# Will this change to a Trainium2 kernel pass its check?

The kernel runs 3 model parts in a row (gptneo, yuan, nllbd) on the 8 cores of one Trainium2 chip. It is written with Tile and Bass and kept as a source tree under src/, which a build step joins into one file. The check builds it, runs it in the instruction-level simulator with the race detector on, and compares the outputs with a reference. The source before the change passes.

## The change

~~~diff
--- a/src/schedule.py
+++ b/src/schedule.py
@@ -16,9 +16,9 @@
     keys_values = yuan_load.keys(k) + yuan_load.values(k)
     w_qk = [(*pair, None) for c in range(2) for pair in yuan_load.projection(k, c)]
     stream.feed(k, 0, load.up(k) + load.down(k))
-    stream.feed(k, yuan.KEY_LOADS[0], keys_values[:12], ahead=4)
+    stream.feed(k, yuan.KEY_LOADS, keys_values[:16], ahead=4)
     stream.feed(k, yuan.W_LOADS, w_qk, ahead=4)
-    stream.feed(k, yuan.KEY_LOADS[12], keys_values[12:])
+    stream.feed(k, yuan.VALUE_LOADS, keys_values[16:])
     stream.feed(k, nllbd.ATT_LOADS, [load for i in range(3) for load in nllbd_load.projection(k, i)])
     consts.make(k)
     k.act.wait_ge(k.sem["boot"], consts.BOOT)
@@ -34,10 +34,10 @@
     stream.batch(k, "w_v", yuan_load.projection(k, 2), k.act)
     vectors.emit(k)
     nllbd_vectors.emit(k)
-    for n in range(yuan.EARLY[0]):
+    for n in range(yuan.EARLY):
         keys.emit(k, n)
     finish.emit(k)
-    for n in range(yuan.EARLY[0], yuan.EARLY[1]):
+    for n in range(yuan.EARLY, 32):
         keys.emit(k, n)
 def yuan_layer(k):
     project.emit(k)
@@ -46,11 +46,7 @@
     consts.causal(k, nllbd.NEG)
     stream.batch(k, "w_o", yuan_load.w_o(k), k.pool)
     exchange.gather(k, k.at["y0_all"][:, :, :], k.at["y0"][:, :], "got_y0")
-    first = yuan.EARLY[1]
-    for n in range(32):
-        if first + n < 32:
-            keys.emit(k, first + n)
-        scores.emit(k, n)
+    scores.emit(k)
     soft.emit(k)
     values.emit(k)
     output.emit(k)
--- a/src/yuan/config.py
+++ b/src/yuan/config.py
@@ -2,9 +2,9 @@
 WIDTH, HEADS, DEPTH, PAST = 2048, 2, 128, 128
 COLS = WIDTH // 8
 EPS, SCALE = 1e-06, 0.088388348
-EARLY = 14, 24
-KEY_LOADS = (*range(END_LOADS, END_LOADS + 12), *range(END_LOADS + 16, END_LOADS + 20))
-W_LOADS = END_LOADS + 12
+EARLY = 14
+KEY_LOADS = END_LOADS
+W_LOADS = END_LOADS + 16
 VALUE_LOADS = END_LOADS + 20
 LAST_LOADS = END_LOADS + 36
 EIGHT = ("core_a", "core_b", "hbm")
--- a/src/yuan/keys.py
+++ b/src/yuan/keys.py
@@ -1,8 +1,8 @@
-from src.common import evac, pe
+from src.common import evac, exchange, pe
 from src.common.names import LOAD, RING
 from src.yuan import config
 def emit(k, n):
-    at, sem, i, bank = k.at, k.sem, config.KEY_LOADS[n // 2], k.bf16("keys", n % 4)
+    at, sem, i, bank = k.at, k.sem, config.KEY_LOADS + n // 2, k.bf16("keys", n % 4)
     k.pe.wait_ge(sem[f"ring{i % RING}"], LOAD * (i // RING + 1))
     if n >= 4:
         k.pe.wait_ge(sem["kt_dve" if n % 2 else "kt_act"], n // 2 - 1)
@@ -11,6 +11,8 @@
     out = at["kt"][:, n, :].rearrange("p (c r s) -> p c r s", c=8, r=8)
     tile = bank.rearrange("p (r c s) -> p c r s", c=8, r=8)
     engine, done = ((k.act, sem["kt_act"]), (k.dve, sem["kt_dve"]))[n % 2]
+    if n in (27, 28):
+        engine.wait_ge(sem["sent"], exchange.SENT)
     engine.wait_ge(sem["kt_pe"], n + 1)
     evac.copy(k, engine, out, tile).then_inc(done, 1)
 
--- a/src/yuan/scores.py
+++ b/src/yuan/scores.py
@@ -1,18 +1,18 @@
 from src.yuan import rotate
-def emit(k, n):
+def emit(k):
     at, sem = k.at, k.sem
-    if n == 0:
-        k.pe.wait_ge(sem["rot_dve"], rotate.SPREAD)
-        k.pe.wait_ge(sem["qkv_act"], 1)
-    k.pe.wait_ge(sem["kt_dve" if n % 2 else "kt_act"], n // 2 + 1)
+    k.pe.wait_ge(sem["rot_dve"], rotate.SPREAD)
+    k.pe.wait_ge(sem["qkv_act"], 1)
+    k.pe.wait_ge(sem["kt_act"], 16)
+    k.pe.wait_ge(sem["kt_dve"], 16)
     for h in range(2):
-        for f in range(4):
-            c = 2 * f + h
-            mm = k.pe.matmul(
-                k.psum["scores"][h][32 * f : 32 * f + 32, 0:128],
-                at["spread"][:, 4 * h + f, n * 32 : n * 32 + 32], at["kt"][:, n, c * 128 : c * 128 + 128],
-                start=n == 0, stop=n == 31, tile_position=(0, 32 * f),
-            )
-        if n == 31:
-            mm.then_inc(sem["sc_pe"], 1)
+        for n in range(32):
+            for f in range(4):
+                c = 2 * f + h
+                mm = k.pe.matmul(
+                    k.psum["scores"][h][32 * f : 32 * f + 32, 0:128],
+                    at["spread"][:, 4 * h + f, n * 32 : n * 32 + 32], at["kt"][:, n, c * 128 : c * 128 + 128],
+                    start=n == 0, stop=n == 31, tile_position=(0, 32 * f),
+                )
+        mm.then_inc(sem["sc_pe"], 1)
 
~~~

## Review

The change moves key transposes 24 to 31 ahead of yuan_layer, where 0 to 23 already stand, reorders the ring loads and adds a wait on the semaphore sent at n 27 and 28. The question here is in what order src/schedule.py emits the loads, the keys, the exchange and the scores.

~~~text
$ cat -n src/schedule.py | sed -n '1,80p'
1	from src.common import bias, consts, exchange, pe, stream
2	from src.common.names import ACT, BF16, DVE
3	from src.gptneo import down, finish, load, norm, up
4	from src.nllbd import attend, memory, merge, mlp, plan, project as nllbd_project
5	from src.nllbd import config as nllbd
6	from src.nllbd import finish as nllbd_finish
7	from src.nllbd import load as nllbd_load
8	from src.nllbd import norm as nllbd_norm
9	from src.nllbd import vectors as nllbd_vectors
10	from src.yuan import keys, output, project, rotate, scores, soft, values, vectors
11	from src.yuan import config as yuan
12	from src.yuan import load as yuan_load
13	def gptneo_layer(k):
14	    stream.batch(k, "rows", load.rows(k), k.act)
15	    stream.batch(k, "small", load.small(k), k.act)
16	    keys_values = yuan_load.keys(k) + yuan_load.values(k)
17	    w_qk = [(*pair, None) for c in range(2) for pair in yuan_load.projection(k, c)]
18	    stream.feed(k, 0, load.up(k) + load.down(k))
19	    stream.feed(k, yuan.KEY_LOADS[0], keys_values[:12], ahead=4)
20	    stream.feed(k, yuan.W_LOADS, w_qk, ahead=4)
21	    stream.feed(k, yuan.KEY_LOADS[12], keys_values[12:])
22	    stream.feed(k, nllbd.ATT_LOADS, [load for i in range(3) for load in nllbd_load.projection(k, i)])
23	    consts.make(k)
24	    k.act.wait_ge(k.sem["boot"], consts.BOOT)
25	    consts.table(k, ACT.Gelu_apprx_tanh)
26	    norm.emit(k)
27	    stream.batch(k, "cos", yuan_load.small(k), k.pool)
28	    stream.batch(k, "small3", nllbd_load.small(k), k.pool)
29	    load.own_columns(k)
30	    consts.later(k)
31	    up.emit(k)
32	    consts.table(k, ACT.Exp)
33	    down.emit(k)
34	    stream.batch(k, "w_v", yuan_load.projection(k, 2), k.act)
35	    vectors.emit(k)
36	    nllbd_vectors.emit(k)
37	    for n in range(yuan.EARLY[0]):
38	        keys.emit(k, n)
39	    finish.emit(k)
40	    for n in range(yuan.EARLY[0], yuan.EARLY[1]):
41	        keys.emit(k, n)
42	def yuan_layer(k):
43	    project.emit(k)
44	    rotate.emit(k)
45	    bias.make(k)
46	    consts.causal(k, nllbd.NEG)
47	    stream.batch(k, "w_o", yuan_load.w_o(k), k.pool)
48	    exchange.gather(k, k.at["y0_all"][:, :, :], k.at["y0"][:, :], "got_y0")
49	    first = yuan.EARLY[1]
50	    for n in range(32):
51	        if first + n < 32:
52	            keys.emit(k, first + n)
53	        scores.emit(k, n)
54	    soft.emit(k)
55	    values.emit(k)
56	    output.emit(k)
57	def attention(k):
58	    at, sem = k.at, k.sem
59	    stream.feed(k, nllbd.ATT_LOADS + 3, nllbd_load.attention(k))
60	    nllbd_load.own_columns(k)
61	    k.pe.wait_ge(sem["causal"], 2)
62	    nllbd_norm.emit(k, 0, at["y1_all"], "got_y1")
63	    nllbd_project.own(k)
64	    k.pe.wait_ge(sem["proj_act"], 2)
65	    k.pe.wait_ge(sem["proj_dve"], 1)
66	    attend.emit(
67	        k, 0, at["qkt"][:, 0:128], at["qkt"][:, 128:256], [at["v3"]], nllbd_vectors.own(k, "b_v"),
68	        at["mixt3"][:, :], at["mixes3"][:, :, :], "got_mix3",
69	    )
70	    memory.turn(k)
71	    pe.warm(k, 2)
72	    merge.emit(k, 0, at["mixes3"], "got_mix3")
73	    memory.keys(k)
74	    pe.warm(k, 2)
75	    k.pe.wait_ge(sem["got_x2"], exchange.ALL)
76	    memory.values(k)
77	    nllbd_norm.emit(k, 1, at["all_x2"], "got_x2")
78	    nllbd_project.cross(k)
79	    k.pe.wait_ge(sem["proj_act"], 3)
80	    k.pe.wait_ge(sem["mem_act"], 4)
~~~

The lines showed keys 0 to 13 before finish.emit, 14 to 23 after it, and 24 to 31 interleaved with scores inside yuan_layer until now. The question here is which lines of src/ use the names kt, KEY_LOADS, W_LOADS, VALUE_LOADS, LAST_LOADS, EARLY or the kt semaphores.

~~~text
$ grep -rnE 'kt_|"kt"|KEY_LOADS|W_LOADS|VALUE_LOADS|LAST_LOADS|EARLY|END_LOADS|ATT_LOADS' src
src/gptneo/config.py:8:END_LOADS = 17
src/nllbd/config.py:1:from src.yuan.config import LAST_LOADS
src/nllbd/config.py:5:ATT_LOADS = LAST_LOADS
src/nllbd/config.py:6:MEM_LOADS = LAST_LOADS + 4
src/nllbd/config.py:7:O_LOADS = LAST_LOADS + 7, LAST_LOADS + 8
src/nllbd/config.py:8:UP_LOADS = LAST_LOADS + 9
src/nllbd/config.py:9:DOWN_LOADS = LAST_LOADS + 11
src/nllbd/project.py:6:    for i in range(config.ATT_LOADS, config.ATT_LOADS + 3):
src/nllbd/project.py:23:    at, sem, i = k.at, k.sem, config.ATT_LOADS + 3
src/schedule.py:19:    stream.feed(k, yuan.KEY_LOADS[0], keys_values[:12], ahead=4)
src/schedule.py:20:    stream.feed(k, yuan.W_LOADS, w_qk, ahead=4)
src/schedule.py:21:    stream.feed(k, yuan.KEY_LOADS[12], keys_values[12:])
src/schedule.py:22:    stream.feed(k, nllbd.ATT_LOADS, [load for i in range(3) for load in nllbd_load.projection(k, i)])
src/schedule.py:37:    for n in range(yuan.EARLY[0]):
src/schedule.py:40:    for n in range(yuan.EARLY[0], yuan.EARLY[1]):
src/schedule.py:49:    first = yuan.EARLY[1]
src/schedule.py:59:    stream.feed(k, nllbd.ATT_LOADS + 3, nllbd_load.attention(k))
src/common/arena.py:18:    (B, 65536, (("kt", [128, 32, 1024], BF16),)),
src/yuan/config.py:1:from src.gptneo.config import END_LOADS
src/yuan/config.py:5:EARLY = 14, 24
src/yuan/config.py:6:KEY_LOADS = (*range(END_LOADS, END_LOADS + 12), *range(END_LOADS + 16, END_LOADS + 20))
src/yuan/config.py:7:W_LOADS = END_LOADS + 12
src/yuan/config.py:8:VALUE_LOADS = END_LOADS + 20
src/yuan/config.py:9:LAST_LOADS = END_LOADS + 36
src/yuan/values.py:9:        i = config.VALUE_LOADS + g // 2
src/yuan/project.py:20:            i = config.W_LOADS + 2 * c + t // 8
src/yuan/plan.py:3:    "kt_pe", "kt_act", "kt_dve",
src/yuan/scores.py:7:    k.pe.wait_ge(sem["kt_dve" if n % 2 else "kt_act"], n // 2 + 1)
src/yuan/scores.py:13:                at["spread"][:, 4 * h + f, n * 32 : n * 32 + 32], at["kt"][:, n, c * 128 : c * 128 + 128],
src/yuan/load.py:11:    return [(k.at["kv"][:, n : n + 2, :], past[:, n : n + 2, :], ("kt_pe", n + 2)) for n in range(0, 32, 2)]
src/yuan/keys.py:5:    at, sem, i, bank = k.at, k.sem, config.KEY_LOADS[n // 2], k.bf16("keys", n % 4)
src/yuan/keys.py:8:        k.pe.wait_ge(sem["kt_dve" if n % 2 else "kt_act"], n // 2 - 1)
src/yuan/keys.py:10:    pe.transposes(k, bank, tiles).then_inc(sem["kt_pe"], 1)
src/yuan/keys.py:11:    out = at["kt"][:, n, :].rearrange("p (c r s) -> p c r s", c=8, r=8)
src/yuan/keys.py:13:    engine, done = ((k.act, sem["kt_act"]), (k.dve, sem["kt_dve"]))[n % 2]
src/yuan/keys.py:14:    engine.wait_ge(sem["kt_pe"], n + 1)
~~~

The question here is where the semaphore sent and the count exchange.SENT are set, incremented and waited on across the whole of src/.

~~~text
$ grep -rnE '"sent"|SENT' src
src/schedule.py:88:    k.pool.wait_ge(sem["sent"], 8 * exchange.SENT)
src/schedule.py:103:    k.pool.wait_ge(sem["sent"], 11 * exchange.SENT)
src/schedule.py:110:        k.pool.wait_ge(k.sem["sent"], 5 * exchange.SENT)
src/common/semaphores.py:7:    "sent",
src/common/exchange.py:2:SENT = 16
src/common/exchange.py:4:    k.pool.remote_dma_broadcast_einops(out, src, k.sem[sem], k.sem["sent"], repeat="R p c -> S p R c")
src/common/exchange.py:6:    k.pool.remote_dma_broadcast_einops(out, src, k.sem[sem], k.sem["sent"], repeat="R (j t) c -> S (R j) t c", sizes={"t": 8})
src/common/exchange.py:8:    k.pool.remote_dma_broadcast_einops(out, src, k.sem[sem], k.sem["sent"], rearrange="R p S c -> S p R c")
~~~

Those lines showed SENT is 16, all sent increments come from broadcasts in src/common/exchange.py, and kt is a tile listed in src/common/arena.py. The question here is at which byte offsets kt lies and which other tiles share that region.

~~~text
$ cat -n src/common/arena.py | sed -n '1,80p'
1	from math import prod
2	from src.common.names import BF16, F32
3	BASE, END = 16512, 229344
4	A = BASE
5	B = A + 65536
6	D = B + 65536
7	E = D + 24576
8	LANES = (
9	    (A, 65536, (("w_up", [128, 16, 1024], BF16), ("w_down", [128, 8, 2048], BF16))),
10	    (B, 2048, (("gb3", [6, 1024], BF16),)),
11	    (B + 32768, 1024, (("gb_rows", [32, 128], BF16), ("x_own", [128, 256], BF16))),
12	    (B + 40960, 24576, (
13	        ("x", [128, 2048], BF16), ("h", [128, 2048], BF16), ("ht", [128, 16, 128], BF16), ("hidt", [128, 8, 128], BF16),
14	        ("part", [128, 8, 256], BF16), ("parts", [128, 8, 256], BF16), ("b_up", [1, 1024], BF16),
15	    )),
16	    (B + 40960, 512, (("y0sq", [128, 256], BF16),)),
17	    (A, 65536, (("kv", [128, 32, 1024], BF16),)),
18	    (B, 65536, (("kt", [128, 32, 1024], BF16),)),
19	    (D, 24576, (("w_qkv", [128, 3, 8, 512], BF16),)),
20	    (E, 8192, tuple((f"turn{i}", [128, 256], F32) for i in (1, 2, 3, 4))),
21	    (E, 8192, (
22	        ("p0", [128, 128], F32), ("p1", [128, 128], F32), ("pn", [128, 256], BF16), ("pt", [128, 256], BF16),
23	        ("pd", [128, 8, 256], BF16),
24	    )),
25	    (E, 8192, (("y1_all", [128, 16, 70], F32),)),
26	    (E + 8192, 16384, (("spread", [128, 8, 1024], BF16),)),
27	    (D, 24576, (("pick", [8, 8, 128], BF16), ("causal", [128, 128], BF16))),
28	    (E + 8192, 16384, (
29	        ("mixes3", [128, 8, 128], BF16), ("mixesc", [128, 8, 128], BF16), ("parts3", [128, 8, 128], BF16),
30	        ("all_x2", [128, 8, 70], F32), ("all_x3", [128, 8, 70], F32), ("y2_all", [128, 8, 128], BF16),
31	    )),
32	    (B, 65536, (
33	        ("w_att", [128, 4, 8, 128], BF16), ("w_o3", [128, 8, 128], BF16), ("w_co3", [128, 8, 128], BF16),
34	        ("w_up3", [128, 8, 512], BF16), ("w_down3", [128, 4, 1024], BF16),
35	    )),
36	    (A, 65536, (
37	        ("mem", [128, 3, 1024], BF16), ("memt", [128, 8, 384], BF16), ("w_ck", [128, 8, 128], BF16),
38	        ("w_cv", [128, 8, 128], BF16), ("h3", [128, 1024], BF16), ("ht3", [128, 8, 128], BF16), ("mv3", [128, 2], F32),
39	        ("rstd3", [128, 1], F32), ("qkt", [128, 256], BF16), ("qct", [128, 128], BF16), ("v3", [128, 128], BF16),
40	        ("p3", [128, 2, 384], BF16), ("inv3", [128, 2, 128], BF16), ("pt3", [128, 2, 384], BF16),
41	        ("shift3", [128, 2], F32), ("tot3", [128, 2], F32), ("mixt3", [128, 128], BF16), ("mixtc", [128, 128], BF16),
42	        ("own_x2", [128, 128], F32), ("msg_x2", [128, 70], F32), ("msg_x3", [128, 70], F32),
43	        ("own_x3", [128, 128], F32), ("x_own3", [128, 64], F32), ("hidt3", [128, 512], BF16),
44	        ("part3", [128, 8, 128], BF16), ("y2", [128, 128], BF16),
45	    )),
46	    (E + 24576, END - E - 24576, (
47	        ("ident", [128, 128], BF16), ("perm", [128, 128], BF16), ("unperm", [128, 128], BF16), ("ones", [1, 128], BF16),
48	        ("mhalf", [128, 1], F32), ("spare", [128, 1], F32), ("own8", [128, 8], F32),
49	        ("gb", [128, 32], F32), ("b_down", [1, 256], BF16), ("g_next", [1, 256], BF16), ("g_next32", [128, 2], F32),
50	        ("stats", [128, 4, 6], F32), ("mv", [128, 2], F32), ("rstd", [128, 1], F32), ("y0", [128, 256], BF16),
51	        ("msg0", [128, 129], F32), ("msgs0", [128, 8, 129], F32), ("y0_all", [128, 8, 256], BF16),
52	        ("w_o", [128, 16, 256], BF16), ("turns", [1, 192], BF16), ("cos", [128, 128], F32), ("sin", [128, 64], F32),
53	        ("ms", [128, 1], F32), ("rs", [128, 1], F32), ("rsq", [128, 1], F32), ("q16", [128, 256], BF16),
54	        ("v16", [128, 256], BF16), ("s_new", [128, 2], F32), ("p_new", [128, 2], F32), ("shift", [128, 2], F32),
55	        ("sum", [128, 2], F32), ("tot", [128, 2], F32), ("diag0", [128, 128], BF16), ("diag1", [128, 128], BF16),
56	        ("mixt", [128, 256], BF16), ("mixes", [128, 8, 256], BF16), ("y1", [128, 2, 70], F32),
57	        ("gb3f", [128, 6, 8], F32), ("own3t", [128, 6], F32), ("up3t", [128, 4], F32), ("kct", [128, 384], BF16),
58	        ("vc", [128, 384], BF16), ("own3", [6, 128], BF16), ("cols3", [3, 128], BF16), ("up3", [4, 128], BF16),
59	    )),
60	)
61	def spots():
62	    out = {}
63	    for base, room, tensors in LANES:
64	        at = base
65	        for name, shape, dtype in tensors:
66	            out[name] = (at, shape, dtype)
67	            at += -(-prod(shape[1:]) * (4 if dtype == F32 else 2) // 32) * 32
68	        assert at <= base + room, (tensors[0][0], at - base, room)
69	    return out
70	def place(nc, name, offset, shape, dtype):
71	    return nc.alloc_sbuf_tensor_at(name, shape, dtype, offset=offset)
~~~

The order in src/schedule.py places finish.emit after keys 0 to 13. The question here is which engine does what in src/gptneo/finish.py, and where its exchange is issued.

~~~text
$ cat -n src/gptneo/finish.py | sed -n '1,60p'
1	from src.common import exchange
2	from src.common.names import ACT, BF16, OP
3	def emit(k):
4	    at, sem = k.at, k.sem
5	    acc = k.psum["y0"][0][:, 0:256]
6	    k.pe.wait_ge(sem["x_own"], 16)
7	    k.pe.matmul(acc, at["perm"][:, :], at["x_own"][:, :], start=True, stop=False)
8	    k.pe.matmul(acc, at["ones"][:, :], at["b_down"][:, :], start=False, stop=False)
9	    k.pe.wait_ge(sem["got_parts"], exchange.ALL)
10	    for r in range(8):
11	        mm = k.pe.matmul(acc, at["perm"][:, :], at["parts"][:, r, :], start=False, stop=r == 7)
12	    mm.then_inc(sem["sum_pe"], 1)
13	    k.dve.wait_ge(sem["sum_pe"], 1)
14	    k.dve.tensor_copy(at["y0"][:, :], acc).then_inc(sem["sum_dve"], 1)
15	    k.act.wait_ge(sem["sum_dve"], 1)
16	    k.act.activation(
17	        at["y0sq"][:, :], at["y0"][:, :], ACT.Square, accum_out=at["msg0"][:, 128:129]
18	    ).then_inc(sem["sum_act"], 1)
19	    k.pe.wait_ge(sem["sum_dve"], 1)
20	    k.pe.wait_ge(sem["vec_dve"], 3)
21	    for i in range(2):
22	        k.pe.transpose(
23	            k.bf16("y0t")[:, i * 128 : i * 128 + 128], at["y0"][:, i::2], at["ident"][:, :]
24	        ).then_inc(sem["sum_pe"], 1)
25	    k.dve.wait_ge(sem["vec_dve"], 3)
26	    k.dve.wait_ge(sem["sum_pe"], 3)
27	    for i in range(2):
28	        k.dve.tensor_scalar(
29	            at["msg0"][:, i * 64 : i * 64 + 64].bitcast(BF16), k.bf16("y0t")[:, i * 128 : i * 128 + 128],
30	            at["g_next32"][:, i : i + 1], None, op0=OP.mult,
31	        ).then_inc(sem["sum_dve"], 1)
32	    k.pool.wait_ge(sem["sum_act"], 1)
33	    k.pool.wait_ge(sem["sum_dve"], 3)
34	    exchange.gather(k, at["msgs0"][:, :, :], at["msg0"][:, :], "got_y0t")
~~~

The lines placed kt rows over x, h, ht, hidt, part, parts and b_up, whose base is B + 40960. Three hazards stand: part overwritten while being sent, sent counted by several broadcasts, w_att loaded over kt on sc_pe. The question here is where each exchange broadcast is issued.

~~~text
$ grep -rnE 'exchange\.(gather|scatter|gather_rows)|remote_dma|trigger' src
src/gptneo/down.py:24:    exchange.scatter(k, at["parts"][:, :, :], at["part"][:, :, :], "got_parts")
src/gptneo/finish.py:34:    exchange.gather(k, at["msgs0"][:, :, :], at["msg0"][:, :], "got_y0t")
src/nllbd/mlp.py:40:    exchange.scatter(k, at["parts3"][:, :, :], at["part3"][:, :, :], "got_parts3")
src/nllbd/merge.py:27:    exchange.gather(k, at[f"all_x{u + 2}"][:, :, :], msg[:, :], f"got_x{u + 2}")
src/nllbd/finish.py:14:    exchange.gather(k, at["y2_all"][:, :, :], at["y2"][:, :], "got_y2")
src/nllbd/attend.py:44:    exchange.gather_rows(k, mixes, mixt, arrived)
src/schedule.py:48:    exchange.gather(k, k.at["y0_all"][:, :, :], k.at["y0"][:, :], "got_y0")
src/common/exchange.py:4:    k.pool.remote_dma_broadcast_einops(out, src, k.sem[sem], k.sem["sent"], repeat="R p c -> S p R c")
src/common/exchange.py:6:    k.pool.remote_dma_broadcast_einops(out, src, k.sem[sem], k.sem["sent"], repeat="R (j t) c -> S (R j) t c", sizes={"t": 8})
src/common/exchange.py:8:    k.pool.remote_dma_broadcast_einops(out, src, k.sem[sem], k.sem["sent"], rearrange="R p S c -> S p R c")
src/yuan/output.py:6:    exchange.gather(k, at["mixes"][:, :, :], at["mixt"][:, :], "got_mix")
src/yuan/output.py:26:    exchange.gather(k, flat[0].rearrange("p (r c) -> p r c", r=8), flat[1], "got_y1")
~~~

The question here is which lines of src/ increment or wait on sc_pe, including any load gate that uses it.

~~~text
$ grep -rnE 'sc_pe|"scores"|"keys"' src
src/nllbd/load.py:18:    return [(k.at["w_att"][:, i, :, :], tiles(k, ("w_q", "w_k", "w_v", "w_cq")[i]), ("sc_pe", 2))]
src/common/banks.py:10:    "keys": (4, 5, 6, 7),
src/common/banks.py:13:    "scores": (0, 1),
src/yuan/soft.py:8:    scores = [bank[:, 0:128] for bank in k.psum["scores"]]
src/yuan/soft.py:11:        k.dve.wait_ge(sem["sc_pe"], h + 1)
src/yuan/plan.py:6:    "sc_pe", "soft_dve", "soft_act",
src/yuan/scores.py:12:                k.psum["scores"][h][32 * f : 32 * f + 32, 0:128],
src/yuan/scores.py:17:            mm.then_inc(sem["sc_pe"], 1)
src/yuan/keys.py:5:    at, sem, i, bank = k.at, k.sem, config.KEY_LOADS[n // 2], k.bf16("keys", n % 4)
~~~

The grep of exchange calls showed src/gptneo/down.py line 24 issuing the scatter of part. The question here is which engines write part, what Pool waits on before that scatter, and what else stands in src/gptneo/down.py.

~~~text
$ cat -n src/gptneo/down.py | sed -n '1,40p'
1	from src.common import evac, exchange
2	from src.common.names import LOAD, RING
3	from src.gptneo import config
4	def emit(k):
5	    at, sem = k.at, k.sem
6	    for j in range(8):
7	        i = config.DOWN_LOADS + j
8	        k.pe.wait_ge(sem[f"ring{i % RING}"], LOAD * (i // RING + 1))
9	        k.pe.wait_ge(sem["up_act"], 1 + j // 4)
10	        for n in range(4):
11	            mm = k.pe.matmul(
12	                k.psum["down1"][n][:, :], at["hidt"][:, j, :], at["w_down"][:, j, n * 512 : n * 512 + 512],
13	                start=j == 0, stop=j == 7,
14	            )
15	            if j == 7:
16	                mm.then_inc(sem["down_pe"], 1)
17	    for n in range(4):
18	        engine, done = ((k.act, sem["down_act"]), (k.dve, sem["down_dve"]))[n % 2]
19	        out = at["part"][:, 2 * n : 2 * n + 2, :].rearrange("p a c -> p (a c)")
20	        engine.wait_ge(sem["down_pe"], n + 1)
21	        evac.copy(k, engine, out, k.psum["down1"][n][:, :]).then_inc(done, 1)
22	    k.pool.wait_ge(sem["down_act"], 2)
23	    k.pool.wait_ge(sem["down_dve"], 2)
24	    exchange.scatter(k, at["parts"][:, :, :], at["part"][:, :, :], "got_parts")
~~~

The PE order changes around src/yuan/project.py, now behind all 32 keys. The question here is what PE, ACT and DVE do in src/yuan/project.py, and which waits it uses.

~~~text
$ cat -n src/yuan/project.py | sed -n '1,60p'
1	from src.common import exchange
2	from src.common.names import ACT, BF16, LOAD, OP, RING
3	from src.yuan import config
4	def emit(k):
5	    at, sem = k.at, k.sem
6	    k.dve.wait_ge(sem["got_y0t"], exchange.ALL)
7	    k.dve.tensor_reduce(at["ms"][:, :], at["msgs0"][:, :, 128], axis=k.x_axis, op=OP.add).then_inc(sem["rms"], 1)
8	    k.dve.wait_ge(sem["rms"], 1)
9	    k.dve.tensor_scalar(
10	        at["ms"][:, :], at["ms"][:, :], 1.0 / config.WIDTH, config.EPS, op0=OP.mult, op1=OP.add
11	    ).then_inc(sem["rms"], 1)
12	    k.pool.wait_ge(sem["rms"], 2)
13	    k.pool.tensor_tensor(at["rs"][:, :], at["ms"][:, :], at["mhalf"][:, :], OP.pow).then_inc(sem["rms"], 1)
14	    k.dve.wait_ge(sem["rms"], 3)
15	    k.dve.tensor_scalar(at["rsq"][:, :], at["rs"][:, :], config.SCALE, None, op0=OP.mult).then_inc(sem["rms"], 1)
16	    k.pe.wait_ge(sem["got_y0t"], exchange.ALL)
17	    for t in range(16):
18	        xt = at["msgs0"][:, t // 2, t % 2 * 64 : t % 2 * 64 + 64].bitcast(BF16)
19	        for c in range(3):
20	            i = config.W_LOADS + 2 * c + t // 8
21	            if t % 8 == 0 and c == 2:
22	                k.pe.wait_ge(sem["w_v"], 16 * 2)
23	            elif t % 8 == 0:
24	                k.pe.wait_ge(sem[f"ring{i % RING}"], LOAD * (i // RING + 1))
25	            w = at["w_qkv"][:, c, t // 2, t % 2 * 256 : t % 2 * 256 + 256]
26	            mm = k.pe.matmul(k.psum["qkv"][c][:, 0:256], xt, w, start=t == 0, stop=t == 15)
27	            if t == 15:
28	                mm.then_inc(sem["qkv_pe"], 1)
29	    k.act.wait_ge(sem["rms"], 3)
30	    k.act.wait_ge(sem["qkv_pe"], 3)
31	    k.act.activation(at["v16"][:, :], k.psum["qkv"][2][:, 0:256], ACT.Copy, scale=at["rs"][:, :]).then_inc(sem["qkv_act"], 1)
~~~

The exchange lines show Pool issues the scatter of part, then the gather of msg0, then the gather of y0, all counting on sent. The question here is what waits in src/schedule.py lines 81 to 112 use sent and with what multiples.

~~~text
$ cat -n src/schedule.py | sed -n '80,130p'
80	    k.pe.wait_ge(sem["mem_act"], 4)
81	    vc = [at["vc"][:, j * 128 : j * 128 + 128] for j in range(3)]
82	    attend.emit(
83	        k, 1, at["qct"][:, :], at["kct"][:, :], vc, nllbd_vectors.own(k, "b_cv"), at["mixtc"][:, :], at["mixesc"][:, :, :],
84	        "got_mixc",
85	    )
86	    pe.warm(k, 8)
87	    k.dve.nop().then_inc(sem["att_done"], 1)
88	    k.pool.wait_ge(sem["sent"], 8 * exchange.SENT)
89	    k.pool.nop().then_inc(sem["att_sent"], 1)
90	def mlp_half(k):
91	    at, sem = k.at, k.sem
92	    stream.feed(k, nllbd.O_LOADS[1], nllbd_load.mlp(k))
93	    merge.emit(k, 1, at["mixesc"], "got_mixc")
94	    pe.warm(k, 8)
95	    k.pe.wait_ge(sem["got_x3"], exchange.ALL)
96	    nllbd_norm.emit(k, 2, at["all_x3"], "got_x3")
97	    mlp.up(k)
98	    mlp.down(k)
99	    nllbd_finish.emit(k)
100	    k.sp.wait_ge(sem["got_y2"], exchange.ALL)
101	    k.sp.clobber_nop([k.sp.lower_ap(at["y2_all"][:, :, :])])
102	    k.sp.nop().then_inc(sem["y2_here"], 1)
103	    k.pool.wait_ge(sem["sent"], 11 * exchange.SENT)
104	    k.pool.nop().then_inc(sem["mlp_done"], 1)
105	def run(k):
106	    with k.tc.tile_critical(name="gptneo_yuan", no_gpsimd_drain=True):
107	        gptneo_layer(k)
108	        yuan_layer(k)
109	        pe.warm(k, 10)
110	        k.pool.wait_ge(k.sem["sent"], 5 * exchange.SENT)
111	        for name in ("y0", "y1"):
112	            k.sp.wait_ge(k.sem["got_" + name], exchange.ALL)
113	            k.sp.clobber_nop([k.sp.lower_ap(k.at[name + "_all"][:, :, :])])
114	    with k.tc.tile_critical(name="attention", done=plan.attention_done(k)):
115	        attention(k)
116	    for f in range(4):
117	        k.sp.dma_start(k.outs[0][f::4, :], k.flat("y0_all")[32 * f : 32 * f + 32, :])
118	    k.sp.dma_start(k.outs[1][:, :].rearrange("p (n c) -> p n c", n=16), k.at["y1_all"][:, :, 0:64].bitcast(BF16))
119	    k.tc.no_sync_barrier()
120	    with k.tc.tile_critical(sync_engine=DVE, name="mlp", done=plan.mlp_done(k)):
121	        mlp_half(k)
122	    k.sp.dma_start(k.outs[2][:, :], k.flat("y2_all"))
~~~

All waits on sent so far use totals 5, 8 and 11 times SENT, while the change waits on one. The question here is which docs lines tell of semaphore waits that increments of several DMAs, unordered among themselves, can satisfy.

~~~text
$ grep -rnE '[Rr]ace detector|different increments|out of order|partial(ly)? (increment|count)|two DMAs|same semaphore|one semaphore' docs
(library or docs, not printed)
~~~

The docs grep pointed to docs/trainium-docs/engines/05-dma-engines.md line 152, on two transfers in flight counting on one semaphore. The question here is what that page says of such counts, in the lines around it.

~~~text
$ cat -n docs/trainium-docs/engines/05-dma-engines.md | sed -n '136,186p'
(library or docs, not printed)
~~~

The docs say that a count of 16 on a semaphore shared by two transfers in flight can be reached before the first has landed. The question for the run is whether the wait on sent at one SENT is reported, and under which class.

## Verdict

1. The change moves keys 24 to 31 before project, loads every key block before w_qk, and lets scores start after all 32 copies.
2. arena.py puts kt rows of 2048 bytes over x, h, ht, hidt, part (rows 27, 28), parts (29, 30) and b_up (31). parts: PE reads it in finish.py line 11 before transposing key 29, and the copy waits on kt_pe; closed.
3. part is the source of the scatter in down.py line 24. Before, copies 27 and 28 stood behind got_y0t waits in project.py, so every core had received the part rows. Now they wait for sent at 16.
4. Pool issues that scatter, then the gather of msg0 in finish.py line 34, then y0's, each counting on sent with no wait for it between them. finish waits for got_parts, which proves arrivals here, not the end of this core's send. The DMA page says two transfers in flight can fill such a count together. So 16 does not single out the scatter; the other waits use totals of 5, 8 and 11 times SENT. Likely a semaphore race; a data race on part would be the other report.
5. w_att, at B over kt, waits for sc_pe 2, after the last read of kt; closed.
6. The lines behind bias.make, consts.causal and vectors were not opened; open, weighed as low.

Forecast: semaphore race.

## The check

~~~text
tile_stack_gptneo_yuan_nllbd.py: 45 modules, 1173 lines
E   concourse.bass_interp.WorkerRaceCondition: Worker process crashed during simulation: 1 (exit code 1), 2 (exit code 1), 4 (exit code 1), 6 (exit code 1), 7 (exit code 1)
E   Worker 1 raised bass_rust.SemaphoreRace: DVE (I-1062) waits for semaphore $109 sent >= 16, which can be met by Pool (I-671) (incremented it to 16) and also by Pool (I-894) (incremented it to 32): on hardware the wait may pass after either.
E   (The other workers' errors are in this exception's `raised`, and on stderr.)
1 failed
~~~

## Finding the cause

The run reported a SemaphoreRace: the DVE wait on sent at 16 can be met by the Pool increment to 16 and by the one to 32. The question here is whether the other crashed workers in check.log raised the same report or a different one.

~~~text
$ grep -rnE 'raised bass_rust|SemaphoreRace|RaceCondition|can be met|potentially conflicting|uninitialized' check.log
29:bass_rust.SemaphoreRace: DVE (I-1062) waits for semaphore $109 sent >= 16, which can be met by Pool (I-671) (incremented it to 16) and also by Pool (I-894) (incremented it to 32): on hardware the wait may pass after either.
43:bass_rust.SemaphoreRace: DVE (I-1062) waits for semaphore $109 sent >= 16, which can be met by Pool (I-671) (incremented it to 16) and also by Pool (I-894) (incremented it to 32): on hardware the wait may pass after either.
57:bass_rust.SemaphoreRace: DVE (I-1062) waits for semaphore $109 sent >= 16, which can be met by Pool (I-671) (incremented it to 16) and also by Pool (I-894) (incremented it to 32): on hardware the wait may pass after either.
71:bass_rust.SemaphoreRace: DVE (I-1062) waits for semaphore $109 sent >= 16, which can be met by Pool (I-671) (incremented it to 16) and also by Pool (I-894) (incremented it to 32): on hardware the wait may pass after either.
85:bass_rust.SemaphoreRace: DVE (I-1062) waits for semaphore $109 sent >= 16, which can be met by Pool (I-671) (incremented it to 16) and also by Pool (I-894) (incremented it to 32): on hardware the wait may pass after either.
99:E   concourse.bass_interp.WorkerRaceCondition: Worker process crashed during simulation: 1 (exit code 1), 2 (exit code 1), 4 (exit code 1), 6 (exit code 1), 7 (exit code 1)
100:E   Worker 1 raised bass_rust.SemaphoreRace: DVE (I-1062) waits for semaphore $109 sent >= 16, which can be met by Pool (I-671) (incremented it to 16) and also by Pool (I-894) (incremented it to 32): on hardware the wait may pass after either.
~~~

The question here is which lines of src/ read or write b_up, ht, hidt, part and parts, the tiles under kt rows 24 to 31 that now lose the got_y0t order.

~~~text
$ grep -rnE '"(b_up|ht|hidt|part|parts)"' src
src/gptneo/down.py:12:                k.psum["down1"][n][:, :], at["hidt"][:, j, :], at["w_down"][:, j, n * 512 : n * 512 + 512],
src/gptneo/down.py:19:        out = at["part"][:, 2 * n : 2 * n + 2, :].rearrange("p a c -> p (a c)")
src/gptneo/down.py:24:    exchange.scatter(k, at["parts"][:, :, :], at["part"][:, :, :], "got_parts")
src/gptneo/norm.py:29:            evac.affine(k, engine, at["ht"][:, t, :], tile, gain, bias).then_inc(done, 1)
src/gptneo/up.py:16:                at["w_up"][:, t, j * 128 : j * 128 + 128], at["ht"][:, t, :],
src/gptneo/up.py:23:            at["b_up"][:, j * 128 : j * 128 + 128], at["ones"][:, :],
src/gptneo/up.py:31:            at["hidt"][:, 4 * half : 4 * half + 4, :], k.psum["hid1"][half][:, :].rearrange("p (j n) -> p j n", j=4),
src/gptneo/finish.py:11:        mm = k.pe.matmul(acc, at["perm"][:, :], at["parts"][:, r, :], start=False, stop=r == 7)
src/gptneo/load.py:19:        (k.at["b_up"][:, :], k.ins["gptneo_b_up"][:].unsqueeze(0)),
src/nllbd/config.py:16:    **{f"nllbd_{n}": (EIGHT,) for n in (*OWN, *COLUMNS, "b_up")},
src/nllbd/load.py:10:    return out + [(k.at["up3"][:, :], vec("b_up").rearrange("(j n) -> j n", n=128))]
src/common/arena.py:13:        ("x", [128, 2048], BF16), ("h", [128, 2048], BF16), ("ht", [128, 16, 128], BF16), ("hidt", [128, 8, 128], BF16),
src/common/arena.py:14:        ("part", [128, 8, 256], BF16), ("parts", [128, 8, 256], BF16), ("b_up", [1, 1024], BF16),
~~~

The question here is in what order src/gptneo/up.py has PE read ht and b_up and which engine writes hidt.

~~~text
$ cat -n src/gptneo/up.py | sed -n '1,40p'
1	from src.common.names import ACT, LOAD, RING
2	from src.gptneo import config
3	from src.gptneo.load import SMALL
4	def emit(k):
5	    at, sem = k.at, k.sem
6	    for t in range(16):
7	        i = config.UP_LOADS + t // 2
8	        k.pe.wait_ge(sem[f"ring{i % RING}"], LOAD * (i // RING + 1))
9	        if t // 4 % 2 == 0:
10	            k.pe.wait_ge(sem["n1_act"], t // 8 * 4 + t % 4 + 1)
11	        else:
12	            k.pe.wait_ge(sem["n1_dve"], 12 + t // 8 * 4 + t % 4 + 1)
13	        for j in range(8):
14	            k.pe.matmul(
15	                k.psum["hid1"][j // 4][:, j % 4 * 128 : j % 4 * 128 + 128],
16	                at["w_up"][:, t, j * 128 : j * 128 + 128], at["ht"][:, t, :],
17	                start=t == 0 and j % 4 == 0, stop=False, skip_group_check=True,
18	            )
19	    k.pe.wait_ge(sem["small"], 16 * SMALL)
20	    for j in range(8):
21	        mm = k.pe.matmul(
22	            k.psum["hid1"][j // 4][:, j % 4 * 128 : j % 4 * 128 + 128],
23	            at["b_up"][:, j * 128 : j * 128 + 128], at["ones"][:, :],
24	            start=False, stop=j % 4 == 3, skip_group_check=True,
25	        )
26	        if j % 4 == 3:
27	            mm.then_inc(sem["up_pe"], 1)
28	    for half in range(2):
29	        k.act.wait_ge(sem["up_pe"], half + 1)
30	        k.act.activation(
31	            at["hidt"][:, 4 * half : 4 * half + 4, :], k.psum["hid1"][half][:, :].rearrange("p (j n) -> p j n", j=4),
32	            ACT.Gelu_apprx_tanh,
33	        ).then_inc(sem["up_act"], 1)
~~~

The question here is what src/yuan/soft.py does first on DVE and ACT after the scores.

~~~text
$ cat -n src/yuan/soft.py | sed -n '1,40p'
1	from src.common import softmax
2	from src.common.names import ACT, OP
3	from src.yuan import rotate
4	EXPANDED, DIAGONAL = 17, 19
5	def emit(k):
6	    at, sem, d, a = k.at, k.sem, k.sem["soft_dve"], k.sem["soft_act"]
7	    col = lambda name, h: at[name][:, h : h + 1]
8	    scores = [bank[:, 0:128] for bank in k.psum["scores"]]
9	    k.dve.wait_ge(sem["rot_dve"], rotate.SCORE)
10	    for h in range(2):
11	        k.dve.wait_ge(sem["sc_pe"], h + 1)
12	        softmax.shift(k, col("shift", h), scores[h], d)
13	    for h in range(2):
14	        k.dve.wait_ge(d, h + 1)
15	        k.dve.tensor_scalar(col("shift", h), col("s_new", h), -1.0, col("shift", h), op0=OP.mult, op1=OP.min).then_inc(d, 1)
16	    for h in range(2):
17	        k.act.wait_ge(d, h + 3)
18	        softmax.exp(k, at[f"p{h}"][:, :], scores[h], col("shift", h), col("sum", h), a)
19	        k.act.activation(col("p_new", h), col("s_new", h), ACT.Exp, bias=col("shift", h)).then_inc(a, 1)
20	    k.dve.wait_ge(a, 4)
21	    k.dve.tensor_tensor(at["tot"][:, :], at["sum"][:, :], at["p_new"][:, :], OP.add).then_inc(d, 1)
22	    k.dve.wait_ge(d, 5)
23	    softmax.inverse(k, at["tot"][:, :], d)
24	    k.dve.wait_ge(d, 6)
25	    for h in range(2):
26	        out = at["pn"][:, :].rearrange("p (r h s) -> p h r s", r=8, h=2)[:, h, :, :]
27	        k.dve.tensor_scalar(
28	            out, at[f"p{h}"][:, :].rearrange("p (r s) -> p r s", r=8), col("tot", h), None, op0=OP.mult
29	        ).then_inc(d, 1)
30	    k.dve.wait_ge(d, 8)
31	    k.dve.transpose(at["pt"][:, :], at["pn"][:, :]).then_inc(d, 1)
32	    k.dve.wait_ge(d, 9)
33	    for c in range(8):
34	        k.dve.tensor_scalar(at["pd"][:, c, :], at["pt"][:, :], at["own8"][:, c : c + 1], None, op0=OP.mult).then_inc(d, 1)
35	    for h in range(2):
36	        softmax.diagonal(k, at[f"diag{h}"][:, :], at["unperm"][:, :], col("p_new", h), d, col("tot", h))
~~~

All the reports in check.log name the same DVE wait, and PE reads of ht and b_up stand before its key transposes. soft.py waits on counts of rot_dve and sc_pe. The question here is whether ordering the msg0 gather behind the end of the scatter cures the report.

The message names a DVE wait for sent >= 16 and two Pool increments, to 16 and to 32. The wait is the one the change adds in keys.py for key 27, the first of the two and the odd one, which DVE copies. The increments are the scatter of part in down.py line 24 and likely the msg0 gather in finish.py line 34, the next broadcast on Pool. Pool issues the gather after sum_act and sum_dve, which say nothing of the scatter's own end, so both sends can be in flight on one semaphore and 16 does not prove that part was read. A Pool wait for the first SENT before the gather makes any count of 16 belong to the scatter, and leaves the keys ahead of project.

~~~diff
--- a/src/gptneo/finish.py
+++ b/src/gptneo/finish.py
@@ -31,5 +31,6 @@
         ).then_inc(sem["sum_dve"], 1)
     k.pool.wait_ge(sem["sum_act"], 1)
     k.pool.wait_ge(sem["sum_dve"], 3)
+    k.pool.wait_ge(sem["sent"], exchange.SENT)
     exchange.gather(k, at["msgs0"][:, :, :], at["msg0"][:, :], "got_y0t")
 
~~~

The check likely passes: with the gather started only after sent has reached 16, the waits at keys 27 and 28 can be met by the scatter's increment alone. The main doubt is whether another overlap of the early kt rows, hidden so far by this report, shows next.

~~~text
tile_stack_gptneo_yuan_nllbd.py: 45 modules, 1174 lines
Relative error of output 0 in the simulator: 2.730e-03
Relative error of output 1 in the simulator: 3.980e-03
Relative error of output 2 in the simulator: 6.624e-03
1 passed
~~~

## Why

In src/yuan/keys.py the change makes the copies of keys 27 and 28, whose kt rows lie over part, wait for sent to reach 16. The scatter of part in src/gptneo/down.py adds to sent, and so does the later gather of msg0 in src/gptneo/finish.py; Pool issued that gather without waiting for the scatter's own count. The changed kernel's check raised SemaphoreRace: the DVE wait could be met by the Pool increment to 16 or to 32. With a Pool wait for sent at 16 added before the gather, it passed. The runs do not show whether part would have been overwritten early; the report named no bytes.

In these runs, the wait at 16 failed while Pool could start another broadcast on sent first; waits on sent held where Pool waited for that count before any further broadcast.

Read before the verdict: src/schedule.py:1-80, src/common/arena.py:1-80, src/gptneo/finish.py:1-60, src/gptneo/down.py:1-40, src/yuan/project.py:1-60, src/schedule.py:80-130, docs/trainium-docs/engines/05-dma-engines.md:136-186.
